# Will this change to a Trainium2 kernel pass its check?

The kernel runs 3 model parts in a row (w2v, aftf, olmo1) on the 8 cores of one Trainium2 chip. It is written with Tile and Bass and kept as a source tree under src/, which a build step joins into one file. The check builds it, runs it in the instruction-level simulator with the race detector on, and compares the outputs with a reference. The source before the change passes.

## The change

~~~diff
--- a/src/common/arena.py
+++ b/src/common/arena.py
@@ -17,7 +17,7 @@
         check(plan)
         base = nc.lookup_mloc(slab).addr
         self.t = {n: nc.alloc_sbuf_tensor_at(n, list(s), t, offset=base + o) for n, (o, s, t, _, _) in plan.items()}
-        for name, shape in (("y0_root", [1280, 1024]), ("y1_root", [512, 1024]), *((f"y2_root{c}", [256, 512]) for c in range(4))):
+        for name, shape in (("y0_root", [1280, 1024]), ("y1_root", [512, 1024]), ("y2_root", [256, 2048])):
             self.t[name] = nc.dram_tensor(name, shape, BF16)
         self.pair = [nc.alloc_psum_tensor(f"pair{i}", [128, 2, 512], F32) for i in range(PAIRS)]
     def __getitem__(self, name):
--- a/src/common/exchange.py
+++ b/src/common/exchange.py
@@ -27,7 +27,7 @@
     cc, sems = K.round
     arrived = next(sems)
     for place, src in parts(0):
-        K.nc.gpsimd.dma_start(out=place, in_=src)
+        K.nc.sync.dma_start(out=place, in_=src)
     for arm in K.tc.SwitchCoreId([mybir.EngineType.Pool], n=128):
         rank = arm.logical % CORES
         if rank:
--- a/src/common/stores.py
+++ b/src/common/stores.py
@@ -6,7 +6,7 @@
     exchange.to_root(K, dst, parts)
 def send_rows(K, dst, src):
     exchange.to_root(K, dst, lambda rank: [(dst[32 * rank : 32 * rank + 32, :], src[:, :])])
-def store(K, out, src, column=0):
+def store(K, out, src):
     with K.tc.If(K.rank == 0):
-        K.nc.sync.dma_start(out=K.outs[out][:, column : column + src.shape[1]], in_=src[:, :])
+        K.nc.sync.dma_start(out=K.outs[out][:, :], in_=src[:, :])
 
--- a/src/olmo1/down.py
+++ b/src/olmo1/down.py
@@ -26,7 +26,7 @@
         s.last(s.act, a["y1T"], a.pair[3])
 def total(K, ch):
     nc, a = K.nc, K.A
-    parts, res, yT, y, ident = a[f"p3_d{ch}"], a["y1T"], a[f"y3T{ch}"], a[f"y3_{ch}"], a["ident"]
+    parts, res, yT, y, ident = a[f"p3_d{ch}"], a["y1T"], a[f"y3T{ch}"], a["y3"], a["ident"]
     with section(K, f"total_olmo1_{ch}") as s:
         ps, rows = a.bank(4)[:, 0:128], a.half(6)[0:32, 0:512]
         nc.tensor.matmul(ps, lhsT=ident[:, :], rhs=res[:, 128 * (ch % 2) : 128 * (ch % 2) + 128], start=True, stop=False)
@@ -37,7 +37,7 @@
         for n in range(4):
             step = nc.tensor.transpose(rows[:, 128 * n : 128 * n + 128], yT[:, 32 * n : 32 * n + 32], ident[:, :])
         s.dve.wait(s.pe.tick(step))
-        s.dve.tick(nc.vector.tensor_copy(y[:, :], rows))
+        s.dve.tick(nc.vector.tensor_copy(y[:, 512 * ch : 512 * ch + 512], rows))
         s.last(s.pe, parts, res, ident, yT)
         s.last(s.dve, y, a.pair[2], a.pair[3])
 
--- a/src/olmo1/plan.py
+++ b/src/olmo1/plan.py
@@ -1,13 +1,13 @@
 from src.common.types import BF16, F32
 KB = 1024
-AT = {"gate00": 0, "gate01": 8, "up00": 46, "up01": 54, "gate10": 86, "gate11": 8, "up10": 16, "up11": 54}
-SPAN = {"gate00": (2, 15), "up00": (2, 15), "gate01": (2, 8), "up01": (2, 8), "gate10": (10, 16), "up10": (11, 16), "gate11": (9, 15), "up11": (9, 15)}
+AT = {"gate00": 0, "gate01": 8, "up00": 46, "up01": 54, "gate10": 16, "gate11": 54, "up10": 8, "up11": 54}
+SPAN = {"gate00": (2, 15), "up00": (2, 15), "gate01": (2, 8), "up01": (2, 8), "gate10": (11, 16), "up10": (9, 16), "gate11": (13, 15), "up11": (9, 12)}
 DOWN = {"dn00": (70, 13), "dn01": (78, 13), "dn10": (165, 16), "dn11": (26, 16)}
 PLAN = {
     **{n: (o * KB, (128, 8, 512), BF16, *SPAN[n]) for n, o in AT.items()},
     **{n: (o * KB, (128, 2, 2048), BF16, since, 17) for n, (o, since) in DOWN.items()},
-    **{f"ft0{i}": ((16 + i) * KB, (128, 512), BF16, 6, 9) for i in range(3)},
-    **{f"ft1{i}": ((62 + i) * KB, (128, 512), BF16, 12, 15) for i in range(3)},
+    **{f"ft0{i}": ((16 + i) * KB, (128, 512), BF16, 6, 8) for i in range(3)},
+    **{f"ft1{i}": ((102 + i) * KB, (128, 512), BF16, 9, 15) for i in range(3)},
     "z3_s": (67 * KB, (128, 8, 32), BF16, 15, 16),
     "z3_d": (135 * KB, (128, 8, 256), BF16, 11, 16),
     **{f"hid3_s{q}": ((62 + q) * KB, (128, 2, 256), BF16, 16, 17) for q in range(4)},
@@ -18,7 +18,7 @@
     **{f"p3_d{ch}": ((127 + 2 * ch) * KB, (128, 8, 128), BF16, 16, 17) for ch in range(4)},
     **{f"y3T{ch}": (67 * KB + 512 + 256 * (ch % 2), (128, 128), BF16, 17, 17) for ch in range(2)},
     **{f"y3T{ch}": (66 * KB + 512 + 256 * (ch % 2), (128, 128), BF16, 17, 17) for ch in (2, 3)},
-    **{f"y3_{ch}": ((121 + ch) * KB, (32, 512), BF16, 17, 17) for ch in range(4)},
+    "y3": (121 * KB, (32, 2048), BF16, 17, 17),
     "vec3": (197 * KB + 320, (128, 16), F32, 0, 15),
     "vec3_b": (197 * KB + 384, (128, 16), BF16, 0, 5),
 }
--- a/src/schedule.py
+++ b/src/schedule.py
@@ -39,7 +39,8 @@
         near.weigh(K)
         qkv.run(K, 0)
         load.residual(K)
-        qkv.run(K, 1, load.second(K) + aftf_load.early(K))
+        qkv.run(K, 1, load.second(K) + olmo1_load.gate_up(K, "up00", "up01", "gate00"))
+        load_(K, "olmo1_0", olmo1_load.gate_up(K, "gate01"))
         aftf_load.vectors(K)
         olmo1_load.vectors(K)
         aftf_load.biases(K)
@@ -53,16 +54,20 @@
         project.columns(K, A)
         gather(K, "hA_d", "hA_s")
         attend.steps(K, both, 4)
-        mlp.run(K, A, range(4), loads=olmo1_load.gate_up(K, "up00", "up01", "gate00", "gate01"))
-        mlp.run(K, A, downs=range(4))
+        fold = olmo1_fold.Fold(K, 0)
+        olmo1_fold.steps(K, fold, 10)
+        mlp.run(K, A, range(4), loads=aftf_load.early(K))
+        mlp.run(K, A, downs=range(4), beside=fold, every=2)
         scatter(K, "pA_d0", "pA_s0")
-        mlp.run(K, A, downs=range(4, 8))
+        mlp.run(K, A, downs=range(4, 8), beside=fold, every=2)
         pA = scatter(K, "pA_d1", "pA_s1", later=True)
         attend.steps(K, both, 5)
+        olmo1_fold.steps(K, fold)
         pA()
         scatter(K, "mixB_d", "mixB_s")
         aftf_load.cast(K)
     with exchange.round_of(K, 6, "x1_d", "hB_d", "mix2_d", "h2_d0", "h2_d1", "y0_root"):
+        load_(K, "olmo1_1", olmo1_load.gate_up(K, "up10", "up11"))
         finish.run(K, A, ("stg2", 0))
         enter.run(K, a["yA"])
         project.matmuls(K, B)
@@ -73,13 +78,14 @@
         x1()
         gather(K, "hB_d", "hB_s")
         near.flip(K)
-        fold = olmo1_fold.Fold(K, 0)
+        fold = olmo1_fold.Fold(K, 1)
         olmo1_fold.steps(K, fold, 4)
         warm.run(K, 40)
         mix.run(K, aftf_load.late(K))
         scatter(K, "mix2_d", "mix2_s")
-        olmo1_fold.steps(K, fold, 8)
+        olmo1_fold.steps(K, fold, 4)
         mlp.run(K, B, (0, 1))
+        load_(K, "olmo1_2", olmo1_load.gate_up(K, "gate10", "gate11"))
         project.matmuls(K, P)
         project.norm(K, P)
         mlp.run(K, B, (2,))
@@ -87,13 +93,10 @@
             project.columns(K, p)
             gather(K, p.hd, p.h)
         stores.send_stripes(K, a["y0_root"], w2v.A.stripes, a["yA"])
-        olmo1_fold.steps(K, fold)
-        load_(K, "olmo1_1", olmo1_load.gate_up(K, "up10", "up11", "gate11"))
+        olmo1_fold.steps(K, fold, 4)
         mlp.run(K, B, (3,), (0, 1))
-    fold = olmo1_fold.Fold(K, 1)
     with exchange.round_of(K, 5, "p2_0_d0", "p2_0_d1", "z3_d", "pB_d0", "pB_d1"):
-        olmo1_fold.steps(K, fold, 4)
-        mlp.run(K, C, range(4), range(4), loads=olmo1_load.gate_up(K, "gate10") + olmo1_load.down(K, "dn00", "dn01"))
+        mlp.run(K, C, range(4), range(4), loads=olmo1_load.down(K, "dn00", "dn01"))
         scatter(K, "p2_0_d0", "p2_0_s0")
         mlp.run(K, C, downs=range(4, 8))
         scatter(K, "p2_0_d1", "p2_0_s1")
@@ -106,15 +109,13 @@
         mlp.run(K, B, downs=(7,))
         mlp.run(K, D, range(4))
         down.residual(K)
-        olmo1_fold.steps(K, fold, 6)
-        mlp.run(K, D, downs=range(8), beside=fold, every=2)
         olmo1_fold.steps(K, fold)
+        mlp.run(K, D, downs=range(8))
         z3()
         scatter(K, "pB_d0", "pB_s0")
         scatter(K, "pB_d1", "pB_s1")
-    load_(K, "olmo1_2", olmo1_load.down(K, "dn10", "dn11"))
-    names = [f"p3_d{c}" for c in range(4)] + [f"y2_root{c}" for c in range(4)]
-    with exchange.round_of(K, 12, "p2_1_d0", "p2_1_d1", "y0_root", "y1_root", *names):
+    load_(K, "olmo1_3", olmo1_load.down(K, "dn10", "dn11"))
+    with exchange.round_of(K, 9, "p2_1_d0", "p2_1_d1", "y0_root", "y1_root", "y2_root", *(f"p3_d{c}" for c in range(4))):
         scatter(K, "p2_1_d0", "p2_1_s0")
         scatter(K, "p2_1_d1", "p2_1_s1")
         for q in range(4):
@@ -131,11 +132,10 @@
         stores.send_stripes(K, a["y1_root"], ((0, 1), (256, 1)), a["y2"])
         for c in range(4):
             down.total(K, c)
-            stores.send_rows(K, a[f"y2_root{c}"], a[f"y3_{c}"])
+        stores.send_rows(K, a["y2_root"], a["y3"])
     stores.store(K, 0, a["y0_root"])
     stores.store(K, 1, a["y1_root"])
-    for c in range(4):
-        stores.store(K, 2, a[f"y2_root{c}"], 512 * c)
+    stores.store(K, 2, a["y2_root"])
 def gather(K, dst, src, later=False):
     return exchange.gather(K, K.A[dst][:, :, :], K.A[src][:, :, :], later)
 def scatter(K, dst, src, later=False):
~~~

## Review

The change moves gate and up tiles and fold tiles, and one local copy from the gpsimd queue to the sync queue. What is the order of rounds, loads and folds in the unchanged schedule up to line 80?

~~~text
$ cat -n src/schedule.py | sed -n '1,80p'
1	from src.aftf import enter, mix, near
2	from src.aftf import groups as aftf_groups
3	from src.aftf import load as aftf_load
4	from src.aftf import plan as aftf_plan
5	from src.common import arena, consts, exchange, finish, mlp, project, stores, warm
6	from src.common.context import Kernel
7	from src.olmo1 import down, gateup
8	from src.olmo1 import enter as olmo1_enter
9	from src.olmo1 import fold as olmo1_fold
10	from src.olmo1 import load as olmo1_load
11	from src.olmo1 import plan as olmo1_plan
12	from src.w2v import attend, load, qkv
13	from src.w2v import enter as w2v_enter
14	from src.w2v import config as w2v
15	from src.w2v import plan as w2v_plan
16	from src.w2v.groups import GROUP
17	PLAN = {**consts.PLAN, **w2v_plan.PLAN, **aftf_plan.PLAN, **olmo1_plan.PLAN}
18	def run(tc, ins, outs):
19	    nc = tc.nc
20	    with nc.sbuf_tensor("arena", [128, arena.SIZE // 4], arena.F32) as slab:
21	        K = Kernel(tc, ins, outs, arena.Arena(nc, slab, PLAN))
22	        with tc.manual_schedule():
23	            stages(K)
24	def stages(K):
25	    a, load_ = K.A, K.stream.issue
26	    A, B, (C, D), P = GROUP["A"], GROUP["B"], aftf_groups.STRIPES, aftf_groups.PROJECT
27	    load_(K, "first", load.first(K))
28	    K.read_rank()
29	    load.norm_vectors(K)
30	    consts.make(K)
31	    load_(K, "heads", load.entered(K) + load.heads(K) + aftf_load.positions(K) + load.kept(K))
32	    load.other_vectors(K)
33	    with exchange.round_of(K, 6, "h0_1", "mixA_d", "mixB_d", "hA_d", "pA_d0", "pA_d1"):
34	        load.cast(K, 0, 16)
35	        w2v_enter.run(K)
36	        gather(K, "h0_1", "h0_s")
37	        load.biases(K)
38	        load.cast(K, 16, 39)
39	        near.weigh(K)
40	        qkv.run(K, 0)
41	        load.residual(K)
42	        qkv.run(K, 1, load.second(K) + aftf_load.early(K))
43	        aftf_load.vectors(K)
44	        olmo1_load.vectors(K)
45	        aftf_load.biases(K)
46	        both = attend.Attend(K, (w2v.A, w2v.B))
47	        attend.steps(K, both, 12)
48	        scatter(K, "mixA_d", "mixA_s")
49	        olmo1_load.cast(K)
50	        attend.steps(K, both, 4)
51	        project.matmuls(K, A)
52	        project.norm(K, A)
53	        project.columns(K, A)
54	        gather(K, "hA_d", "hA_s")
55	        attend.steps(K, both, 4)
56	        mlp.run(K, A, range(4), loads=olmo1_load.gate_up(K, "up00", "up01", "gate00", "gate01"))
57	        mlp.run(K, A, downs=range(4))
58	        scatter(K, "pA_d0", "pA_s0")
59	        mlp.run(K, A, downs=range(4, 8))
60	        pA = scatter(K, "pA_d1", "pA_s1", later=True)
61	        attend.steps(K, both, 5)
62	        pA()
63	        scatter(K, "mixB_d", "mixB_s")
64	        aftf_load.cast(K)
65	    with exchange.round_of(K, 6, "x1_d", "hB_d", "mix2_d", "h2_d0", "h2_d1", "y0_root"):
66	        finish.run(K, A, ("stg2", 0))
67	        enter.run(K, a["yA"])
68	        project.matmuls(K, B)
69	        project.columns(K, aftf_groups.ENTER)
70	        x1 = gather(K, "x1_d", "x1_s", later=True)
71	        project.norm(K, B)
72	        project.columns(K, B)
73	        x1()
74	        gather(K, "hB_d", "hB_s")
75	        near.flip(K)
76	        fold = olmo1_fold.Fold(K, 0)
77	        olmo1_fold.steps(K, fold, 4)
78	        warm.run(K, 40)
79	        mix.run(K, aftf_load.late(K))
80	        scatter(K, "mix2_d", "mix2_s")
~~~

The change alters line 30 of src/common/exchange.py. Who increments and who waits on the semaphores of a round, and where does the local copy on the gpsimd queue stand?

~~~text
$ cat -n src/common/exchange.py | sed -n '1,40p'
1	from contextlib import contextmanager
2	from concourse import mybir
3	from concourse.replica_groups import get_cc_xor_peer_info
4	from src.common.section import whole
5	from src.common.types import CORES, GROUPS
6	@contextmanager
7	def round_of(K, transfers, *filled):
8	    outs = [whole(K.A[n]) for n in filled]
9	    with K.tc.collective(replica_groups=GROUPS, shared_outs=outs, sems=transfers) as cc:
10	        K.round = (cc, iter(cc.sems))
11	        yield
12	        assert next(K.round[1], None) is None, "the round has transfers left"
13	def send(K, dst, src, later, **how):
14	    cc, sems = K.round
15	    arrived = next(sems)
16	    with K.nc.named_scope("send_" + src.tensor.name):
17	        inc = cc.remote_dma_broadcast_einops(dst, src, remote_sem=arrived, **how)
18	        if later:
19	            return lambda: cc.wait_inc(arrived, inc, acquire=[dst], block_collective=True)
20	        cc.wait_inc(arrived, inc, acquire=[dst])
21	def gather(K, dst, src, later=False):
22	    flat = src if len(src.shape) == 2 else src.rearrange("p k t -> p (k t)")
23	    return send(K, dst, flat, later, repeat="R p c -> S p R c")
24	def scatter(K, dst, src, later=False):
25	    return send(K, dst, src, later, rearrange="R p S c -> S p R c")
26	def to_root(K, dst, parts):
27	    cc, sems = K.round
28	    arrived = next(sems)
29	    for place, src in parts(0):
30	        K.nc.gpsimd.dma_start(out=place, in_=src)
31	    for arm in K.tc.SwitchCoreId([mybir.EngineType.Pool], n=128):
32	        rank = arm.logical % CORES
33	        if rank:
34	            peer = get_cc_xor_peer_info(arm.logical, rank)
35	            for place, src in parts(rank):
36	                cc.remote_dma(place, src, remote_sem=arrived, pid=peer.peer_pid, routing_id=peer.peer_routing_id, dma_engine_mask=peer.peer_dma_mask)
37	        else:
38	            masks = [get_cc_xor_peer_info(arm.logical + r, r).peer_dma_mask for r in range(1, CORES)]
39	            cc.wait_entry_barrier(synchronizes=[whole(dst)])
40	            cc.wait_inc(arrived, len(parts(0)) * sum(m.bit_count() for m in masks), acquire=[whole(dst)])
~~~

Exchange lines 26 to 40 showed that to_root copies parts(0) locally on gpsimd before the switch, without a wait_inc. What does the rest of the unchanged schedule order after line 80?

~~~text
$ cat -n src/schedule.py | sed -n '80,142p'
80	        scatter(K, "mix2_d", "mix2_s")
81	        olmo1_fold.steps(K, fold, 8)
82	        mlp.run(K, B, (0, 1))
83	        project.matmuls(K, P)
84	        project.norm(K, P)
85	        mlp.run(K, B, (2,))
86	        for p in (C, D):
87	            project.columns(K, p)
88	            gather(K, p.hd, p.h)
89	        stores.send_stripes(K, a["y0_root"], w2v.A.stripes, a["yA"])
90	        olmo1_fold.steps(K, fold)
91	        load_(K, "olmo1_1", olmo1_load.gate_up(K, "up10", "up11", "gate11"))
92	        mlp.run(K, B, (3,), (0, 1))
93	    fold = olmo1_fold.Fold(K, 1)
94	    with exchange.round_of(K, 5, "p2_0_d0", "p2_0_d1", "z3_d", "pB_d0", "pB_d1"):
95	        olmo1_fold.steps(K, fold, 4)
96	        mlp.run(K, C, range(4), range(4), loads=olmo1_load.gate_up(K, "gate10") + olmo1_load.down(K, "dn00", "dn01"))
97	        scatter(K, "p2_0_d0", "p2_0_s0")
98	        mlp.run(K, C, downs=range(4, 8))
99	        scatter(K, "p2_0_d1", "p2_0_s1")
100	        mlp.run(K, B, downs=(2, 3, 4), beside=fold, every=2)
101	        finish.run(K, C, ("stg2", 2))
102	        olmo1_enter.run(K, a["y2"])
103	        mlp.run(K, B, downs=(5, 6))
104	        olmo1_enter.columns(K)
105	        z3 = gather(K, "z3_d", "z3_s", later=True)
106	        mlp.run(K, B, downs=(7,))
107	        mlp.run(K, D, range(4))
108	        down.residual(K)
109	        olmo1_fold.steps(K, fold, 6)
110	        mlp.run(K, D, downs=range(8), beside=fold, every=2)
111	        olmo1_fold.steps(K, fold)
112	        z3()
113	        scatter(K, "pB_d0", "pB_s0")
114	        scatter(K, "pB_d1", "pB_s1")
115	    load_(K, "olmo1_2", olmo1_load.down(K, "dn10", "dn11"))
116	    names = [f"p3_d{c}" for c in range(4)] + [f"y2_root{c}" for c in range(4)]
117	    with exchange.round_of(K, 12, "p2_1_d0", "p2_1_d1", "y0_root", "y1_root", *names):
118	        scatter(K, "p2_1_d0", "p2_1_s0")
119	        scatter(K, "p2_1_d1", "p2_1_s1")
120	        for q in range(4):
121	            gateup.quarter(K, q)
122	        for c in range(2):
123	            down.part(K, c)
124	            scatter(K, f"p3_d{c}", f"p3_s{c}")
125	        finish.run(K, B)
126	        stores.send_stripes(K, a["y0_root"], w2v.B.stripes, a["yB"])
127	        for c in range(2, 4):
128	            down.part(K, c)
129	            scatter(K, f"p3_d{c}", f"p3_s{c}")
130	        finish.run(K, D)
131	        stores.send_stripes(K, a["y1_root"], ((0, 1), (256, 1)), a["y2"])
132	        for c in range(4):
133	            down.total(K, c)
134	            stores.send_rows(K, a[f"y2_root{c}"], a[f"y3_{c}"])
135	    stores.store(K, 0, a["y0_root"])
136	    stores.store(K, 1, a["y1_root"])
137	    for c in range(4):
138	        stores.store(K, 2, a[f"y2_root{c}"], 512 * c)
139	def gather(K, dst, src, later=False):
140	    return exchange.gather(K, K.A[dst][:, :, :], K.A[src][:, :, :], later)
141	def scatter(K, dst, src, later=False):
142	    return exchange.scatter(K, K.A[dst][:, :, :], K.A[src][:, :, :], later)
~~~

Tiles are placed by plan entries with an offset and a span. How does src/common/arena.py place tiles, and what does its check of overlapping spans compare?

~~~text
$ cat -n src/common/arena.py | sed -n '1,28p'
1	from src.common.types import BF16, F32
2	SIZE = 207 * 1024
3	PAIRS = 4
4	def width(shape, dtype):
5	    n = 4 if dtype == F32 else 2
6	    for d in shape[1:]:
7	        n *= d
8	    return n
9	def check(plan):
10	    rows = [(o, o + width(s, t), a, b, n) for n, (o, s, t, a, b) in plan.items()]
11	    for i, (lo, hi, a, b, n) in enumerate(rows):
12	        assert hi <= SIZE and lo % 32 == 0, f"{n} ends at {hi}"
13	        for lo2, hi2, a2, b2, n2 in rows[:i]:
14	            assert hi <= lo2 or hi2 <= lo or b < a2 or b2 < a, f"{n} and {n2} share bytes in stages {max(a, a2)}..{min(b, b2)}"
15	class Arena:
16	    def __init__(self, nc, slab, plan):
17	        check(plan)
18	        base = nc.lookup_mloc(slab).addr
19	        self.t = {n: nc.alloc_sbuf_tensor_at(n, list(s), t, offset=base + o) for n, (o, s, t, _, _) in plan.items()}
20	        for name, shape in (("y0_root", [1280, 1024]), ("y1_root", [512, 1024]), *((f"y2_root{c}", [256, 512]) for c in range(4))):
21	            self.t[name] = nc.dram_tensor(name, shape, BF16)
22	        self.pair = [nc.alloc_psum_tensor(f"pair{i}", [128, 2, 512], F32) for i in range(PAIRS)]
23	    def __getitem__(self, name):
24	        return self.t[name]
25	    def bank(self, i):
26	        return self.pair[i // 2][:, i % 2, :]
27	    def half(self, i):
28	        return self.pair[i // 2][:, i % 2, :].bitcast(BF16)
~~~

The change moves gate, up and ft tiles in src/olmo1/plan.py. Which offsets and spans does the unchanged file give to these tiles and to the others around them?

~~~text
$ cat -n src/olmo1/plan.py | sed -n '1,24p'
1	from src.common.types import BF16, F32
2	KB = 1024
3	AT = {"gate00": 0, "gate01": 8, "up00": 46, "up01": 54, "gate10": 86, "gate11": 8, "up10": 16, "up11": 54}
4	SPAN = {"gate00": (2, 15), "up00": (2, 15), "gate01": (2, 8), "up01": (2, 8), "gate10": (10, 16), "up10": (11, 16), "gate11": (9, 15), "up11": (9, 15)}
5	DOWN = {"dn00": (70, 13), "dn01": (78, 13), "dn10": (165, 16), "dn11": (26, 16)}
6	PLAN = {
7	    **{n: (o * KB, (128, 8, 512), BF16, *SPAN[n]) for n, o in AT.items()},
8	    **{n: (o * KB, (128, 2, 2048), BF16, since, 17) for n, (o, since) in DOWN.items()},
9	    **{f"ft0{i}": ((16 + i) * KB, (128, 512), BF16, 6, 9) for i in range(3)},
10	    **{f"ft1{i}": ((62 + i) * KB, (128, 512), BF16, 12, 15) for i in range(3)},
11	    "z3_s": (67 * KB, (128, 8, 32), BF16, 15, 16),
12	    "z3_d": (135 * KB, (128, 8, 256), BF16, 11, 16),
13	    **{f"hid3_s{q}": ((62 + q) * KB, (128, 2, 256), BF16, 16, 17) for q in range(4)},
14	    "sg0": (193 * KB, (128, 256), F32, 16, 16),
15	    "sg1": (194 * KB, (128, 256), F32, 16, 16),
16	    "y1T": (66 * KB, (128, 256), BF16, 15, 17),
17	    **{f"p3_s{ch}": ((102, 104, 114, 116)[ch] * KB, (128, 8, 128), BF16, 17, 17) for ch in range(4)},
18	    **{f"p3_d{ch}": ((127 + 2 * ch) * KB, (128, 8, 128), BF16, 16, 17) for ch in range(4)},
19	    **{f"y3T{ch}": (67 * KB + 512 + 256 * (ch % 2), (128, 128), BF16, 17, 17) for ch in range(2)},
20	    **{f"y3T{ch}": (66 * KB + 512 + 256 * (ch % 2), (128, 128), BF16, 17, 17) for ch in (2, 3)},
21	    **{f"y3_{ch}": ((121 + ch) * KB, (32, 512), BF16, 17, 17) for ch in range(4)},
22	    "vec3": (197 * KB + 320, (128, 16), F32, 0, 15),
23	    "vec3_b": (197 * KB + 384, (128, 16), BF16, 0, 5),
24	}
~~~

The schedule uses w2v tiles throughout, and moved tiles may share bytes with them. Which offsets and spans does src/w2v/plan.py give?

~~~text
$ cat -n src/w2v/plan.py | sed -n '1,53p'
1	from src.common.types import BF16, F32
2	KB = 1024
3	PLAN = {
4	    **{f"xt{t}": ((46 + 2 * t) * KB, (128, 1024), BF16, 0, 0) for t in range(5)},
5	    "xe1": (56 * KB, (80, 1024), BF16, 0, 0),
6	    "h0_s": (58 * KB, (128, 8, 80), BF16, 0, 1),
7	    "h0_0": (0, (128, 8, 640), BF16, 0, 1),
8	    "h0_1": (10 * KB, (128, 8, 640), BF16, 0, 1),
9	    "wq1": (121 * KB, (128, 8, 128), BF16, 0, 1),
10	    "wk1": (123 * KB, (128, 8, 128), BF16, 0, 1),
11	    "wv1": (125 * KB, (128, 8, 128), BF16, 0, 1),
12	    "vT": (190 * KB, (128, 640), BF16, 1, 1),
13	    "qA": (135 * KB, (128, 512), BF16, 1, 6),
14	    "qB": (136 * KB, (128, 768), BF16, 1, 6),
15	    "kT": (137 * KB + 512, (128, 1280), BF16, 1, 6),
16	    "v": (140 * KB, (128, 10, 128), BF16, 1, 6),
17	    "p0": (142 * KB + 512, (128, 640), BF16, 2, 6),
18	    "p1": (142 * KB + 1792, (128, 640), BF16, 2, 6),
19	    "p2": (142 * KB + 3072, (128, 640), BF16, 2, 6),
20	    "p3": (142 * KB + 4352, (128, 640), BF16, 2, 6),
21	    **{f"pT{i}": ((181 * KB, 147 * KB + 512)[i // 2] + 4480 * (i % 2), (128, 5, 448), BF16, 2, 6) for i in range(4)},
22	    "wo1": (70 * KB, (128, 8, 1024), BF16, 0, 7),
23	    "wup1": (86 * KB, (128, 8, 512), BF16, 0, 9),
24	    "wdn1": (94 * KB, (128, 4, 1024), BF16, 0, 11),
25	    "xA": (102 * KB, (64, 1024), F32, 0, 8),
26	    "xB": (106 * KB, (96, 1024), F32, 0, 13),
27	    "xAb": (110 * KB, (64, 1024), BF16, 0, 1),
28	    "xBb": (112 * KB, (96, 1024), BF16, 0, 1),
29	    "mixA_s": (114 * KB, (128, 8, 64), BF16, 2, 4),
30	    "mixA_d": (115 * KB, (128, 8, 64), BF16, 0, 4),
31	    "mixB_s": (116 * KB, (128, 8, 96), BF16, 3, 7),
32	    "mixB_d": (117 * KB + 512, (128, 8, 96), BF16, 0, 7),
33	    "hA_s": (121 * KB, (128, 8, 64), BF16, 4, 6),
34	    "hB_s": (122 * KB, (128, 8, 96), BF16, 7, 9),
35	    "hA_d": (127 * KB, (128, 8, 512), BF16, 0, 6),
36	    "hB_d": (143 * KB, (128, 8, 768), BF16, 7, 9),
37	    "hidA": (159 * KB, (128, 4, 512), BF16, 6, 6),
38	    "hidB": (159 * KB, (128, 4, 768), BF16, 9, 11),
39	    **{f"pA_s{h}": (165 * KB + 4096 * h, (128, 8, 256), BF16, 6, 8) for h in range(2)},
40	    **{f"pA_d{h}": (173 * KB + 4096 * h, (128, 8, 256), BF16, 0, 8) for h in range(2)},
41	    **{f"pB_s{h}": (181 * KB + 6144 * h, (128, 8, 384), BF16, 11, 13) for h in range(2)},
42	    **{f"pB_d{h}": (143 * KB + 6144 * h, (128, 8, 384), BF16, 11, 13) for h in range(2)},
43	    "yA": (193 * KB, (64, 1024), BF16, 8, 10),
44	    "yB": (195 * KB, (96, 1024), BF16, 13, 14),
45	    "vec1_b": (199 * KB, (128, 40), BF16, 0, 1),
46	    "vec1": (197 * KB, (128, 40), F32, 0, 13),
47	    "bo1": (66 * KB, (96, 1024), BF16, 0, 1),
48	    "bd1": (68 * KB, (96, 1024), BF16, 0, 13),
49	    "st1": (62 * KB + 512, (128, 6, 16), F32, 0, 1),
50	    "stg1": (197 * KB + 768, (128, 2, 16), F32, 4, 13),
51	    "att1": (63 * KB, (128, 20, 4), F32, 2, 6),
52	    "zg": (64 * KB, (96, 1024), BF16, 4, 7),
53	}
~~~

The schedule also uses aftf tiles in the same arena. Which offsets and spans does src/aftf/plan.py give?

~~~text
$ cat -n src/aftf/plan.py | sed -n '1,37p'
1	from src.common.types import BF16, F32
2	KB = 1024
3	PLAN = {
4	    "pos": (42 * KB, (128, 4, 512), BF16, 0, 9),
5	    "nearT": (156 * KB + 256, (128, 1280), BF16, 0, 10),
6	    "wq2": (22 * KB, (128, 8, 128), BF16, 0, 10),
7	    "wk2": (24 * KB, (128, 8, 128), BF16, 0, 10),
8	    "wv2": (20 * KB, (128, 8, 128), BF16, 0, 10),
9	    "wup2": (26 * KB, (128, 8, 512), BF16, 0, 14),
10	    "wdn2": (34 * KB, (128, 4, 1024), BF16, 0, 14),
11	    "wo2": (70 * KB, (128, 8, 1024), BF16, 8, 12),
12	    "x1_s": (123 * KB + 512, (128, 8, 64), BF16, 8, 10),
13	    "x1_d": (135 * KB, (128, 8, 512), BF16, 7, 10),
14	    "heT": (62 * KB, (128, 512), BF16, 10, 10),
15	    "hvT": (63 * KB, (128, 512), BF16, 10, 10),
16	    "sig": (64 * KB, (128, 512), BF16, 10, 10),
17	    "heN": (65 * KB, (128, 4, 128), BF16, 10, 10),
18	    "hvN": (66 * KB, (128, 4, 128), BF16, 10, 10),
19	    "rden": (114 * KB, (128, 512), F32, 10, 10),
20	    "mix2_s": (119 * KB, (128, 8, 64), BF16, 10, 12),
21	    "mix2_d": (120 * KB, (128, 8, 64), BF16, 10, 12),
22	    "xC": (110 * KB, (64, 1024), F32, 8, 15),
23	    "zg2": (205 * KB, (64, 1024), BF16, 8, 15),
24	    **{f"h2_s{h}": (124 * KB + 512 + 512 * h, (128, 8, 32), BF16, 12, 14) for h in range(2)},
25	    **{f"h2_d{h}": ((127 + 4 * h) * KB, (128, 8, 256), BF16, 10, 14) for h in range(2)},
26	    **{f"hid2_{h}": ((155 + 2 * h) * KB, (128, 4, 256), BF16, 14, 14) for h in range(2)},
27	    **{f"p2_{h}_s{j}": ((165 + 8 * h + 2 * j) * KB, (128, 8, 128), BF16, 14, 15) for h in range(2) for j in range(2)},
28	    **{f"p2_{h}_d{j}": ((169 + 8 * h + 2 * j) * KB, (128, 8, 128), BF16, 10, 15) for h in range(2) for j in range(2)},
29	    "y2": (42 * KB, (64, 1024), BF16, 15, 17),
30	    "bo2": (199 * KB, (64, 1024), BF16, 5, 8),
31	    "bd2": (201 * KB, (64, 1024), BF16, 5, 15),
32	    "vec2": (197 * KB + 160, (128, 40), F32, 0, 15),
33	    "vec2_b": (198 * KB, (128, 40), BF16, 0, 7),
34	    "stg2": (197 * KB + 512, (128, 3, 16), F32, 4, 15),
35	    "negmax": (198 * KB + 512, (128, 8), F32, 0, 10),
36	    "bkrow": (198 * KB + 128, (1, 128), BF16, 0, 10),
37	}
~~~

The schedule drives Fold objects as steps and beside mlp. What does src/olmo1/fold.py read and write at each step, and with which waits?

~~~text
$ cat -n src/olmo1/fold.py | sed -n '1,35p'
1	from src.common.section import section
2	from src.common.types import ALU
3	class Fold:
4	    def __init__(self, K, c):
5	        self.K, self.c, self.i, self.scaled, self.added = K, c, 0, [], []
6	        self.todo = [(w, k) for w in ("up", "gate") for k in range(8)]
7	    def into(self, s, _):
8	        self.s = s
9	    def step(self):
10	        if self.i < len(self.todo):
11	            self.scaled.append(self.scale(*self.todo[self.i]))
12	        if 0 < self.i <= len(self.todo):
13	            self.add(*self.todo[self.i - 1])
14	        self.i += 1
15	    def scale(self, w, k):
16	        s, a, nc = self.s, self.K.A, self.K.nc
17	        high, g, t = a[f"{w}{self.c}1"], a["vec3"], a[f"ft{self.c}{self.i % 3}"]
18	        s.last(s.dve, high, g, t)
19	        s.dve.wait(*self.added[-2:-1])
20	        return s.dve.tick(nc.vector.tensor_scalar(out=t[:, :], in0=high[:, k, :], scalar1=g[:, 8 + k : 9 + k], scalar2=None, op0=ALU.mult))
21	    def add(self, w, k):
22	        s, a, nc = self.s, self.K.A, self.K.nc
23	        low, g, t = a[f"{w}{self.c}0"], a["vec3"], a[f"ft{self.c}{(self.i - 1) % 3}"]
24	        s.dve.wait(self.scaled[self.i - 1])
25	        s.last(s.dve, low, g, t)
26	        self.added.append(s.dve.tick(nc.vector.scalar_tensor_tensor(out=low[:, k, :], in0=low[:, k, :], scalar=g[:, k : k + 1], in1=t[:, :], op0=ALU.mult, op1=ALU.add)))
27	def steps(K, fold, n=None):
28	    left = len(fold.todo) + 1 - fold.i
29	    n = left if n is None else min(n, left)
30	    if not n:
31	        return
32	    with section(K, f"fold{fold.c}{fold.i}") as s:
33	        fold.into(s, None)
34	        for _ in range(n):
35	            fold.step()
~~~

Sections hold the waits and ticks between engines. How does src/common/section.py count, wait and release?

~~~text
$ cat -n src/common/section.py | sed -n '1,40p'
1	from contextlib import contextmanager
2	ENGINES = ("tensor", "scalar", "vector", "gpsimd")
3	def whole(t):
4	    return t[tuple(slice(None) for _ in t.shape)]
5	class Clock:
6	    def __init__(self, section, engine, sem):
7	        self.section, self.engine, self.sem, self.n, self.seen = section, engine, sem, 0, {}
8	    def tick(self, step):
9	        step.then_inc(self.sem, 1)
10	        self.n += 1
11	        return self, self.n
12	    def wait(self, *marks):
13	        for clock, n in marks:
14	            if clock.section is self.section and self.seen.get(clock, 0) < n:
15	                self.seen[clock] = n
16	                self.engine.wait_ge(clock.sem, n)
17	class Section:
18	    def __init__(self, nc, sems, done):
19	        self.done, self.at_end, self.loads = done, {}, {}
20	        self.sp = Clock(self, nc.sync, None)
21	        self.clocks = [Clock(self, getattr(nc, e), sem) for e, sem in zip(ENGINES, sems)]
22	        self.pe, self.act, self.dve, self.pool = self.clocks
23	    def free(self, mark, *tensors):
24	        self.done.setdefault((mark[0].sem, mark[1]), []).extend(map(whole, tensors))
25	    def last(self, clock, *tensors):
26	        for t in tensors:
27	            self.at_end[clock, t.name] = t
28	    def close(self):
29	        for (clock, _), t in self.at_end.items():
30	            self.free((clock, clock.n), t)
31	        for c in self.clocks:
32	            if c.n:
33	                self.done.setdefault((c.sem, c.n), [])
34	@contextmanager
35	def section(K, name):
36	    done = {}
37	    with K.nc.named_scope(name), K.tc.tile_critical(name=name, done=done):
38	        s = Section(K.nc, K.sems, done)
39	        yield s
40	        s.close()
~~~

Fold lines 16 to 26 showed vec3, ft and the high tile read on the vector engine, with same-section waits; plan lines show gate00 now due at bytes of h0_0, and up11 and gate11 at 54 KB. Which tiles does src/w2v/qkv.py read in its run with argument 1, and at which mark are its loads put?

~~~text
$ cat -n src/w2v/qkv.py | sed -n '1,48p'
1	from src.common.section import section
2	from src.common.types import ACTF, ALU
3	from src.w2v.config import BLOCK
4	from src.w2v.load import BK, BQ, BV
5	def parts(K, b, k):
6	    h = K.A[f"h0_{b}"]
7	    if b == 0:
8	        return h[:, k, 0:512], h[:, k, 512:640]
9	    return h[:, :, 80 * k : 80 * k + 64], h[:, :, 80 * k + 64 : 80 * k + 80]
10	def run(K, b, loads=()):
11	    nc, a = K.nc, K.A
12	    vec, kT, v = a["vec1"], a["kT"], a["v"]
13	    with section(K, f"qkv{b}") as s:
14	        vT = biased(K, s, a["vT"], 0, a.pair[0], BV, s.pe.tick(columns(K, a.pair[0], "wv1", b)))
15	        K.stream.put(K, s, loads, vT)
16	        biased(K, s, kT, BLOCK * b, a.pair[1], BK, s.pe.tick(columns(K, a.pair[1], "wk1", b)))
17	        queries(K, s, b, s.pe.tick(columns(K, a.pair[2], "wq1", b)))
18	        s.pe.wait(vT)
19	        ps = a.half(6)[:, 0:640]
20	        for t in range(5):
21	            step = nc.tensor.transpose(ps[:, 128 * t : 128 * t + 128], a["vT"][:, 128 * t : 128 * t + 128], a["ident"][:, :])
22	        s.act.wait(s.pe.tick(step))
23	        s.act.tick(nc.scalar.copy(v[:, 5 * b : 5 * b + 5, :], ps.rearrange("p (t f) -> p t f", t=5)))
24	        s.last(s.pe, a[f"h0_{b}"], a["wk1"], a["wq1"], a["wv1"], a["vT"], a["ident"])
25	        s.last(s.act, kT, v, vec, a.pair[0], a.pair[1], a.pair[3])
26	        s.last(s.dve, a["qA"], a["qB"], vec, a.pair[2])
27	def columns(K, ps, w, b):
28	    nc, a = K.nc, K.A
29	    for half, n in ((0, 512), (1, 128)):
30	        for k in range(8):
31	            step = nc.tensor.matmul(ps[:, half, 0:n], lhsT=a[w][:, k, :], rhs=parts(K, b, k)[half], start=k == 0, stop=k == 7)
32	    return step
33	def biased(K, s, out, c0, ps, bias, full):
34	    s.act.wait(full)
35	    for half, c, n in ((0, c0, 512), (1, c0 + 512, 128)):
36	        step = K.nc.scalar.activation(out=out[:, c : c + n], in_=ps[:, half, 0:n], func=ACTF.Identity, bias=K.A["vec1"][:, bias : bias + 1])
37	    return s.act.tick(step)
38	def queries(K, s, b, full):
39	    a, ps, bq = K.A, K.A.pair[2], K.A["vec1"][:, BQ : BQ + 1]
40	    if b == 0:
41	        moves = [(g, c, bank, odd, n, 2) for g, odd in (("qA", 1), ("qB", 0)) for c, bank, n in ((0, 0, 256), (256, 1, 64))]
42	    else:
43	        moves = [("qA", 320, 0, 1, 192, 2), ("qB", 320, 0, 0, 192, 2), ("qB", 512, 0, 384, 128, 1), ("qB", 640, 1, 0, 128, 1)]
44	    s.dve.wait(full)
45	    for g, c, bank, c0, n, by in moves:
46	        src = ps[:, bank, c0 : c0 + n] if by == 1 else ps[:, bank, 0 : 2 * n].rearrange("p (n two) -> p n two", two=2)[:, :, c0]
47	        step = K.nc.vector.tensor_scalar(out=a[g][:, c : c + n], in0=src, scalar1=bq, scalar2=0.125, op0=ALU.add, op1=ALU.mult)
48	    s.dve.tick(step)
~~~

qkv.run 1 reads h0_1. Open hazards: h0 bytes under gate00, tile ordering by address, the root copy on sync. Which pages of docs say how Tile orders tensors placed at one address, shared_outs and switch arms?

~~~text
$ grep -rnE 'alloc_sbuf_tensor_at|shared_outs|tile_critical|wait_entry_barrier|SwitchCoreId|block_collective' docs
(library or docs, not printed)
~~~

The docs grep pointed to docs/trainium-docs/programming-models/02-tile.md lines 86 to 89 and 118 to 160, of which line 154 says, for sections with done=, that tensors put on shared bytes by alloc_sbuf_tensor_at under different names are ordered as if they were one tensor where they are accessed outside the body of such a section, and where that body begins and ends. What exactly do engines wait for at an edge?

~~~text
$ cat -n docs/trainium-docs/programming-models/02-tile.md | sed -n '116,180p'
(library or docs, not printed)
~~~

The docs page showed, for sections with done=, that Tile holds an instruction of a body back until what came before on its own tensors is done, and that at the edges tensors put on shared bytes by alloc_sbuf_tensor_at under different names count as one. Two points stay open: the order of the sync copy inside the library, and whether remote_dma takes the longer rows. Does the changed kernel pass the check?

## Verdict

1. The change loads up00, up01, gate00 and gate01 early, folds half 0 in round 1, moves half-1 tiles and ft1, merges y2_root and y3, and puts the local root copy on sync.
2. Bytes: gate00 (0-8 KB) enters during qkv.run 1, which reads h0_1 (10-20 KB), not h0_0; gate01 (8-16 KB) follows that section. Spans of up10 (from 9), gate10 (from 11) and ft1 (from 9) follow gate01, wv2, wq2, ft0 and xA. By the Tile page, tensors put on shared bytes by alloc_sbuf_tensor_at under different names, as arena.py line 19 does, are ordered as one tensor outside a body and at the edges of a section with done=.
3. One overlap to order is gate11 on up11 at 54 KB. Fold(K, 1) runs 4+4 steps before the load; fold.py line 6 puts eight up scales first, and line 18 lists the high tile, so the load waits for them.
4. Counts: the last round has 2+4+2+1=9 transfers.
5. y3: total writes four disjoint column ranges on vector, listed by s.last, before the send.
6. The weightiest risk is the sync copy beside remote writes. Rows differ, and Tile likely orders copy, barrier and store; no line read closes this. Whether remote_dma takes 4096-byte rows is also open. Both likely hold.

Forecast: passes.

## The check

~~~text
tile_stack_w2v_aftf_olmo1.py: 37 modules, 1232 lines
Relative error of output 0 in the simulator: 3.564e-03
Relative error of output 1 in the simulator: 4.760e-03
Relative error of output 2 in the simulator: 5.818e-03
1 passed
~~~

## What the pass rests on

The check passed with relative errors of 3.564e-03, 4.760e-03 and 5.818e-03, which leaves the mechanism unproved. In the changed schedule the load of gate11 onto the bytes of up11 at 54 KB follows 4+4 steps of Fold(K, 1). What does the check report when one of these eight steps moves behind that load?

The count of fold steps ahead of the load olmo1_2 guards up11, whose bytes at 54 KB gate11 takes over. fold.py line 6 lists eight up scales, and 4+4 steps read slices 0 to 7. With 4+3 steps the eighth slice, k = 7, is still unread when the load is traced. Tile then orders the load after the first seven scales and the eighth scale after the load, so that scale reads up11 bytes last written through gate11, on each core. The spans in the plan are declared by hand and do not notice.

~~~diff
--- a/src/schedule.py
+++ b/src/schedule.py
@@ -83,7 +83,7 @@
         warm.run(K, 40)
         mix.run(K, aftf_load.late(K))
         scatter(K, "mix2_d", "mix2_s")
-        olmo1_fold.steps(K, fold, 4)
+        olmo1_fold.steps(K, fold, 3)
         mlp.run(K, B, (0, 1))
         load_(K, "olmo1_2", olmo1_load.gate_up(K, "gate10", "gate11"))
         project.matmuls(K, P)
~~~

A bad read is likely: the build should pass, then the simulator should stop at the vector-engine scale in section fold17 that reads up11, slice 7, in src/olmo1/fold.py line 20, naming up11 as conflicting with gate11.

~~~text
tile_stack_w2v_aftf_olmo1.py: 37 modules, 1232 lines
E   concourse.bass_interp.WorkerFailure: Worker process crashed during simulation: 1 (exit code 1), 2 (exit code 1), 3 (exit code 1), 4 (exit code 1), 5 (exit code 1), 6 (exit code 1), 7 (exit code 1), 8 (exit code 1)
E   Worker 1 raised RuntimeError: Attempt to read data for sbuf tensor timed_kernel/up11_208 (id: 121) accessed memory that's potentially conflicting with
E     - timed_kernel/gate11_206 (debug: Some(OpDebugInfo(OpDebugInfoData { op_name: None, tensorizer_id: None, filename: Some("tile_stack_w2v_aftf_olmo1.py"), lineno: Some(396), bass_funcname: Some("common_arena__Arena.__init__"), kernel_name: Some("test_tile_stack_w2v_aftf_olmo1:timed_kernel"), 
E    [len(self.mem_ids) = 155]
E   caused by RuntimeError: in instruction I-2226: OpDebugInfo(OpDebugInfoData { op_name: None, tensorizer_id: None, filename: Some("tile_stack_w2v_aftf_olmo1.py"), lineno: Some(736), bass_funcname: Some("olmo1_fold__Fold.scale"), kernel_name: Some("test_tile_stack_w2v_aftf_olmo1:timed_kernel/fold17"), 
E   (The other workers' errors are in this exception's `raised`, and on stderr.)
1 failed
~~~

## Why

In the changed src/schedule.py, Fold(K, 1) takes 4+4 steps before load olmo1_2 brings gate11 onto the 54 KB bytes of up11. src/olmo1/fold.py line 6 lists the eight up slices first, so all eight scales of up11 precede that load in the trace. With 4+3 steps, all eight workers crashed; worker 1 reported a read of up11 potentially conflicting with gate11, in Fold.scale under scope fold17, the eighth scale. That run bears out that the pass needs this scale ahead of the load. The runs do not isolate the root copy on nc.sync, the merged y2_root and y3, or the other moved tiles. In the source before the change and in the version that passed, loads onto a high half's bytes were traced after that half's last scale; the run with one scale traced behind such a load failed.

Read before the verdict: src/schedule.py:1-80, src/common/exchange.py:1-40, src/schedule.py:80-142, src/common/arena.py:1-28, src/olmo1/plan.py:1-24, src/w2v/plan.py:1-53, src/aftf/plan.py:1-37, src/olmo1/fold.py:1-35, src/common/section.py:1-40, src/w2v/qkv.py:1-48, docs/trainium-docs/programming-models/02-tile.md:116-180.
